# Will this change to a Trainium2 kernel pass its check?

The kernel runs 3 model parts in a row (qwen306, citri, f5) on the 8 cores of one Trainium2 chip. It is written with Tile and Bass and kept as a source tree under src/, which a build step joins into one file. The check builds it, runs it in the instruction-level simulator with the race detector on, and compares the outputs with a reference. The source before the change passes.

## The change

~~~diff
--- a/src/citri/gate.py
+++ b/src/citri/gate.py
@@ -11,7 +11,7 @@
     with Section(k, f"citri_gate{b}") as s:
         total = m = s.dve(nc.vector.tensor_reduce(out=t["pool"][:], in_=t["parts"][:].rearrange("p r f -> p f r"), axis=AX.X, op=ALU.add))
         s.sp.need(m)
-        k.stream.pump(s, fill)
+        k.stream.pump(s, fill, gentle=True)
         s.dve.need(m)
         m = s.dve(nc.vector.scalar_tensor_tensor(out=t["pool16"][:], in0=t["pool"][:], scalar=1.0 / POSITIONS, in1=c.span(f"b_down{b}"), op0=ALU.mult, op1=ALU.add))
         half = s.dve(nc.vector.tensor_scalar(out=t["lsh"][:, b, :], in0=c.span(f"ls{b}"), scalar1=0.5, scalar2=None, op0=ALU.mult))
--- a/src/citri/mix.py
+++ b/src/citri/mix.py
@@ -28,7 +28,7 @@
             warm(k, s, WARM["halo"], 4)
             s.pe.need(own)
             s.sp.need(own)
-            k.stream.pump(s, fill)
+            k.stream.pump(s, fill, gentle=True)
         u = []
         for i in range(CT):
             acc = part3(ar.bank(i // 3))[:, i % 3, :]
--- a/src/common/attend.py
+++ b/src/common/attend.py
@@ -49,16 +49,10 @@
         s.act.need(self.mixed[t])
         self.out[t] = self.collect(t, acc)
     def behind(self, t, h):
-        if h == 0:
-            if 0 <= t - 1 < len(self.keys):
-                self.normalize(t - 1)
-            if 0 <= t - 2 < len(self.keys):
-                self.bring(t - 2)
-        else:
-            if 0 <= t - 1 < len(self.keys):
-                self.turn(t - 1)
-            if 0 <= t - 2 < len(self.keys):
-                self.values(t - 2)
+        if t > 0:
+            self.turn(t - 1) if h else self.normalize(t - 1)
+        if t > 1:
+            self.values(t - 2) if h else self.bring(t - 2)
     def run(self):
         n = len(self.keys)
         for u in range(2 * n):
@@ -68,9 +62,12 @@
             self.softmax(u)
             self.behind(u // 2, u % 2)
             yield u
-        for t in (n, n + 1):
-            for h in range(2):
-                self.behind(t, h)
+        self.normalize(n - 1)
+        self.bring(n - 2)
+        self.values(n - 2)
+        self.turn(n - 1)
+        self.bring(n - 1)
+        self.values(n - 1)
         ar, last = self.k.arena, n - 1
         self.s.ends_at(self.turned[last], self.prob, self.k.consts.ident)
         self.s.ends_at(self.mixed[last], self.probT, self.v)
--- a/src/common/stream.py
+++ b/src/common/stream.py
@@ -1,6 +1,8 @@
 from src.common.arena import BF16, P, RING
 from src.common.order import Section
 SEMS = 12
+PIECE = 1024
+FLIGHT = 2
 class Item:
     def __init__(self, name, cols, parts):
         self.name, self.cols, self.parts = name, cols, parts
@@ -22,10 +24,11 @@
     def overwritten(self, item):
         end = item.at + 2 * item.cols
         return [o for o in self.order[: self.order.index(item)] if o.at < end and item.at < o.at + 2 * o.cols]
-    def fill(self, last, *after):
+    def fill(self, last, gentle=False):
         with Section(self.kit, f"stream_{last}") as s:
-            self.pump(s, last)
-    def pump(self, s, last, engines=()):
+            self.pump(s, last, gentle=gentle)
+    def pump(self, s, last, engines=(), gentle=False):
+        flight = []
         while self.issued < len(self.order):
             item = self.order[self.issued]
             self.issued += 1
@@ -34,7 +37,13 @@
                 if before.freed[0] is s:
                     s.sp.need(before.freed[1])
             for j, (view, src) in enumerate(item.parts):
-                item.mark = s.dma(item.sem, view(item.t), src, engines[j] if engines else None)
+                dst = view(item.t)
+                step = max(1, PIECE // dst.shape[-1]) if gentle and len(dst.shape) == 3 else dst.shape[1]
+                for c in range(0, dst.shape[1], step):
+                    s.sp.need(flight[-FLIGHT] if len(flight) >= FLIGHT else None)
+                    item.mark = s.dma(item.sem, dst[:, c : min(c + step, dst.shape[1])], src[:, c : min(c + step, dst.shape[1])], engines[j] if engines else None)
+                    if gentle:
+                        flight.append(item.mark)
             item.section = s
             s.ends_at(item.mark, item.t)
             if item.name == last:
--- a/src/f5/attention.py
+++ b/src/f5/attention.py
@@ -17,7 +17,7 @@
         nc.scalar.preload_act_table(ACT.Exp)
         s.ends_at(marks[0], f["hS"])
         s.ends_at(marks[-1], f["xb"], k.t["y1T"], f["mb"], f["nrm"], f["mod"], f["mod1"])
-def qkv(k, s, fill):
+def qkv(k, s):
     nc, f, c, ar = k.nc, k.f, k.consts, k.arena
     item, loaded = k.stream.use(s, "fqkv")
     warm(k, s, WARM["gather"], 7)
@@ -28,9 +28,6 @@
         for kk in range(KT):
             m = nc.tensor.matmul(ar.bank(j), w[:, kk, 128 * j : 128 * j + 128], f["hA"][:, :, kk, :], start=kk == 0, stop=kk == KT - 1)
         last = s.pe(m)
-        if j == 0:
-            s.sp.need(last)
-            k.stream.pump(s, fill)
         s.act.need(last)
         biased.append(s.act(nc.scalar.activation(f["qb"][:, j, :], ar.bank(j), ACT.Identity, bias=bias, scale=scale)))
     out = []
@@ -54,10 +51,10 @@
     s.ends_at(v, f["qb"])
     s.ends_at(out[1], f["t1"], f["t2"], f["turn"], f["cosT"], f["sinT"], f["bk8"], c.cols[2])
     return out[1], v
-def attention(k, fill):
+def attention(k):
     nc, f = k.nc, k.f
     with Section(k, "f5_attention") as s:
-        ready = qkv(k, s, fill)
+        ready = qkv(k, s)
         def scores(u, acc):
             i, h = u // 2, 64 * (u % 2)
             s.pe.need(*ready)
--- a/src/qwen306/attention.py
+++ b/src/qwen306/attention.py
@@ -1,7 +1,8 @@
 from src.common.attend import Attention
 from src.common.order import Section
-from src.qwen306.config import A_TILES, B_TILES, TILES
+from src.qwen306.config import A_TILES, B_TILES
 from src.qwen306.qkv import STEPS, Qkv
+ORDER = (0, 1, 2, 3, 7, 6, 5, 4)
 EARLY = 4
 def place_of(q, i):
     if i in A_TILES:
@@ -14,26 +15,26 @@
     with Section(k, "qwen_attention") as s:
         x = Qkv(k, s)
         def scores(u, acc):
-            i, h = u // 2, u % 2
+            i, h = ORDER[u // 2], u % 2
             n = 128 * (i + 1)
             for c0 in range(0, n, 512):
                 c1 = min(c0 + 512, n)
                 nc.tensor.matmul(acc[:, c0:c1], q["qkT"][:, h, 128 * i : 128 * i + 128], q["qkT"][:, 2, c0:c1], start=True, stop=c1 < n)
             return nc.tensor.matmul(acc[:, n - 128 : n], c.ident[:], c.mask[:], start=False, stop=True)
         def collect(t, acc):
-            dst, ns = place_of(q, t)
+            dst, ns = place_of(q, ORDER[t])
             return s.act(nc.scalar.copy(dst, acc.rearrange("p (h s t) -> p s h t", h=2, s=ns)))
         def room(u):
-            keys = x.ev_r[u // 2]
+            keys = x.ev_r[ORDER[u // 2]]
             if u < 2 * EARLY:
                 return ar.bank(7 * (u % 2)), (keys, a.exp.get(u - 2), x.ev_t[7])
             return ar.psum[u % 2], (keys, a.exp.get(u - 2), a.exp.get(u - 3), x.ev_r[7], x.ev_q[7])
-        a = Attention(k, s, [i + 1 for i in range(TILES)], q, 64, scores, collect, room, lambda u: u < 2 * EARLY or 7 in x.ev_r)
+        a = Attention(k, s, [i + 1 for i in ORDER], q, 64, scores, collect, room, lambda u: u < 2 * EARLY or 7 in x.ev_r)
         units = a.run()
         for t in range(STEPS):
-            x.step(t)
             if t >= STEPS - EARLY:
                 next(units), next(units)
+            x.step(t)
         for _ in units:
             pass
         x.close()
--- a/src/qwen306/qkv.py
+++ b/src/qwen306/qkv.py
@@ -3,7 +3,7 @@
 from src.qwen306.plan import QKV
 ALU, ACT = mybir.AluOpType, mybir.ActivationFunctionType
 STEPS = TILES + 5
-TURN_X, TURN_HEADS, PROJECT = 0, 1, 2
+TURN_X, TURN_HEADS, PROJECT = (0, 7), 1, (2, 3)
 class Qkv:
     def __init__(self, k, s):
         self.k, self.s, st = k, s, k.q["stat"]
@@ -12,10 +12,10 @@
         self.item, _ = k.stream.use(s, "wqkv")
         self.pe_t, self.ev_t, self.pe_q, self.ev_q, self.roped, self.pe_r, self.ev_r, self.rstd, self.sums, self.ee = ({} for _ in range(10))
     def step(self, t):
+        if t < TILES:
+            self.turn_x(t)
         if t == 1:
             self.scale_weights()
-        if t < TILES:
-            self.turn_x(t)
         if t == 3:
             self.rope_tables()
         if 3 <= t < TILES + 3:
@@ -26,8 +26,8 @@
             self.turn_heads(t - 5)
     def turn_x(self, i):
         nc, q, s = self.k.nc, self.k.q, self.s
-        bank = self.k.arena.bank16(TURN_X)
-        s.pe.need(self.ev_t.get(i - 1))
+        bank = self.k.arena.bank16(TURN_X[i % 2])
+        s.pe.need(self.ev_t.get(i - 2))
         for kk in range(KT):
             m = nc.tensor.transpose(bank[:, 128 * kk : 128 * kk + 128], q[f"xin{i}"][:, kk::8], self.k.consts.ident[:])
         self.pe_t[i] = s.pe(m)
@@ -62,7 +62,7 @@
         s.ends_at(self.tables, q["gain"], q["cos"], q["sin"])
     def project(self, i):
         nc, q, s = self.k.nc, self.k.q, self.s
-        acc = self.k.arena.bank(PROJECT + i % 2)
+        acc = self.k.arena.bank(PROJECT[i % 2])
         s.pe.need(self.scaled, self.ev_t[i], self.ev_q.get(i - 2))
         for name, at, n in QKV:
             s.pe.need(self.scaled_v if name == "v" else None)
--- a/src/schedule.py
+++ b/src/schedule.py
@@ -42,13 +42,13 @@
         halo.edges(k)
         halo.gather(k, x)
 def citri(k):
-    mix(k, 0, "cdown12")
-    citri_gate.gate(k, 0, "fup1")
+    mix(k, 0, "fwo0")
+    citri_gate.gate(k, 0, "fup3")
     qmlp.collect(k)
     qmlp.store(k)
     mix(k, 1, None)
     modulation(k)
-    citri_gate.gate(k, 1, "fup3")
+    citri_gate.gate(k, 1, "fdown3")
 def f5(k):
     f = k.f
     with exchange(k, f["hA"][:]) as x:
@@ -56,7 +56,7 @@
         x.all_gather(f["hA"][:].rearrange("p r k t -> p r (k t)"), f["hS"][:].rearrange("p k t -> p (k t)"), "R p f -> S p R f")
     citri_gate.turn_out(k)
     with exchange(k, f["mA"][:]) as x:
-        f5_attention.attention(k, "fdown3")
+        f5_attention.attention(k)
         x.all_to_all([(f["mA"][:], f["mS"][:])], "R p S t -> S p R t")
     citri_gate.store(k)
     with exchange(k, f["y2all"][:], stream="out") as x:
~~~

## Review

The change touches the stream pump, the attention order, the banks of turn_x and the fill names in schedule.py. This read of src/common/stream.py is to find out how items are placed, how semaphores are assigned and what the pump waits for before it issues a load.

~~~text
$ cat -n src/common/stream.py | sed -n '1,75p'
1	from src.common.arena import BF16, P, RING
2	from src.common.order import Section
3	SEMS = 12
4	class Item:
5	    def __init__(self, name, cols, parts):
6	        self.name, self.cols, self.parts = name, cols, parts
7	        self.at = self.t = self.sem = self.mark = self.section = self.freed = None
8	class Stream:
9	    def __init__(self, kit):
10	        self.kit = kit
11	        self.sems = [kit.tc.alloc_semaphore(f"ring{i}") for i in range(SEMS)]
12	        self.items, self.order, self.issued, self.head = {}, [], 0, 0
13	    def plan(self, loads):
14	        for name, cols, parts in loads:
15	            self.items[name] = item = Item(name, cols, parts)
16	            if self.head + 2 * cols > RING:
17	                self.head = 0
18	            item.at, item.sem = self.head, self.sems[len(self.order) % SEMS]
19	            item.t = self.kit.arena.at(f"w_{name}", [P, cols], BF16, item.at)
20	            self.head += (2 * cols + 31) // 32 * 32
21	            self.order.append(item)
22	    def overwritten(self, item):
23	        end = item.at + 2 * item.cols
24	        return [o for o in self.order[: self.order.index(item)] if o.at < end and item.at < o.at + 2 * o.cols]
25	    def fill(self, last, *after):
26	        with Section(self.kit, f"stream_{last}") as s:
27	            self.pump(s, last)
28	    def pump(self, s, last, engines=()):
29	        while self.issued < len(self.order):
30	            item = self.order[self.issued]
31	            self.issued += 1
32	            for before in self.overwritten(item):
33	                assert before.freed, f"{item.name} would overwrite {before.name}, still in use"
34	                if before.freed[0] is s:
35	                    s.sp.need(before.freed[1])
36	            for j, (view, src) in enumerate(item.parts):
37	                item.mark = s.dma(item.sem, view(item.t), src, engines[j] if engines else None)
38	            item.section = s
39	            s.ends_at(item.mark, item.t)
40	            if item.name == last:
41	                return item
42	    def use(self, s, name):
43	        item = self.items[name]
44	        assert item.section is not None, f"{name} is not loaded yet"
45	        return item, (item.mark if item.section is s else None)
46	    def free(self, s, name, mark):
47	        self.items[name].freed = (s, mark)
48	        s.ends_at(mark, self.items[name].t)
~~~

In stream.py items wrap in a ring of RING bytes, twelve semaphores rotate, and line 33 asserts that an overwritten item is already freed. This read of src/common/order.py is to find out what Section, need, dma and ends_at do, including the count behind a mark and how DMA increments are waited for.

~~~text
$ cat -n src/common/order.py | sed -n '1,80p'
1	from typing import NamedTuple
2	class Mark(NamedTuple):
3	    lane: object
4	    n: int
5	class Lane:
6	    def __init__(self, engine, sem):
7	        self.engine, self.sem, self.n, self.seen = engine, sem, 0, {}
8	    def __call__(self, inst):
9	        inst.then_inc(self.sem, 1)
10	        self.n += 1
11	        return Mark(self, self.n)
12	    def need(self, *marks):
13	        for m in marks:
14	            if m is not None and self.seen.get(m.lane, 0) < m.n:
15	                self.engine.wait_ge(m.lane.sem, m.n)
16	                self.seen[m.lane] = m.n
17	class Section:
18	    def __init__(self, kit, name):
19	        self.kit, self.name, nc = kit, name, kit.nc
20	        self.pe = Lane(nc.tensor, kit.sems["pe"])
21	        self.act = Lane(nc.scalar, kit.sems["act"])
22	        self.dve = Lane(nc.vector, kit.sems["dve"])
23	        self.pool = Lane(nc.gpsimd, kit.sems["pool"])
24	        self.sp = Lane(nc.sync, kit.sems["sp"])
25	        self.dmas, self.ends, self.done = {}, {}, {}
26	    def __enter__(self):
27	        self.guard = self.kit.tc.tile_critical(name=self.name, done=self.done)
28	        self.guard.__enter__()
29	        return self
30	    def dma(self, sem, out, in_, engine=None):
31	        lane = self.dmas.setdefault(id(sem), Lane(None, sem))
32	        (engine or self.kit.nc.sync).dma_start(out=out, in_=in_).then_inc(sem, 16)
33	        lane.n += 16
34	        return Mark(lane, lane.n)
35	    def ends_at(self, mark, *tensors):
36	        for t in tensors:
37	            self.ends[id(t)] = (t, mark)
38	    def __exit__(self, *exc):
39	        if exc[0] is None:
40	            for t, mark in self.ends.values():
41	                self.done.setdefault((mark.lane.sem, mark.n), []).append(t[:])
42	            for lane in (self.pe, self.act, self.dve, self.pool, self.sp, *self.dmas.values()):
43	                if lane.n:
44	                    self.done.setdefault((lane.sem, lane.n), [])
45	        return self.guard.__exit__(*exc)
~~~

In stream.py an overwritten item freed in the same section is waited for at lines 34 and 35. This read of src/schedule.py is to find out the order of the phases and which fill name each of them gives to the pump before the change.

~~~text
$ cat -n src/schedule.py | sed -n '1,80p'
1	from src.citri import gate as citri_gate
2	from src.citri import halo
3	from src.citri import plan as cplan
4	from src.citri.mix import mix
5	from src.common.arena import KEEP
6	from src.common.exchange import exchange
7	from src.f5 import attention as f5_attention
8	from src.f5 import mlp as f5_mlp
9	from src.f5 import plan as fplan
10	from src.f5.setup import modulation
11	from src.qwen306 import mlp as qmlp
12	from src.qwen306 import plan as qplan
13	from src.qwen306.attention import attention
14	from src.qwen306.oproj import own_x
15	from src.qwen306.start import start, turn_vectors, vectors
16	def plans(k):
17	    k.q, k.t, k.f = k.arena.plan(qplan.TABLE, "q"), k.arena.plan(cplan.TABLE, "c"), k.arena.plan(fplan.TABLE, "f") | k.arena.plan(fplan.KEPT, "f", KEEP)
18	    for loads in (qplan.loads, cplan.loads, fplan.loads):
19	        k.stream.plan(loads(k.ins))
20	def run(k):
21	    plans(k)
22	    qwen(k)
23	    citri(k)
24	    f5(k)
25	def qwen(k):
26	    q = k.q
27	    start(k)
28	    own_x(k)
29	    k.stream.fill("cup01")
30	    vectors(k)
31	    halves = [tuple(q[n][:, h].rearrange("p r h t -> p r (h t)") for n in ("mixA", "mixS")) for h in range(2)]
32	    with exchange(k, q["mixA"][:]) as x:
33	        attention(k)
34	        k.stream.fill("cup02")
35	        x.all_to_all(halves, "R p S f -> S p R f")
36	    turn_vectors(k)
37	    qmlp.own_pass(k)
38	    k.stream.fill("cse0")
39	    qmlp.partner_pass(k)
40	    with exchange(k, k.t["eA"][:]) as x:
41	        qmlp.finish(k)
42	        halo.edges(k)
43	        halo.gather(k, x)
44	def citri(k):
45	    mix(k, 0, "cdown12")
46	    citri_gate.gate(k, 0, "fup1")
47	    qmlp.collect(k)
48	    qmlp.store(k)
49	    mix(k, 1, None)
50	    modulation(k)
51	    citri_gate.gate(k, 1, "fup3")
52	def f5(k):
53	    f = k.f
54	    with exchange(k, f["hA"][:]) as x:
55	        f5_attention.enter(k)
56	        x.all_gather(f["hA"][:].rearrange("p r k t -> p r (k t)"), f["hS"][:].rearrange("p k t -> p (k t)"), "R p f -> S p R f")
57	    citri_gate.turn_out(k)
58	    with exchange(k, f["mA"][:]) as x:
59	        f5_attention.attention(k, "fdown3")
60	        x.all_to_all([(f["mA"][:], f["mS"][:])], "R p S t -> S p R t")
61	    citri_gate.store(k)
62	    with exchange(k, f["y2all"][:], stream="out") as x:
63	        f5_mlp.mlp(k)
64	        x.to_zero(f["y2all"][:], f["y2n"][:])
65	    f5_mlp.store(k)
~~~

In order.py each lane counts from zero per Section and a DMA adds 16 to its item semaphore; schedule.py gave the fill names. This read of src/common/attend.py is to find out how normalize, turn, bring and values depend on each other.

~~~text
$ cat -n src/common/attend.py | sed -n '1,80p'
1	from src.common.softmax import RowStats, exp_rows, normalize
2	class Attention:
3	    def __init__(self, k, s, keys, tensors, stats, scores, collect, room=None, ahead=lambda u: True):
4	        self.k, self.s, self.keys = k, s, keys
5	        self.prob, self.probT, self.v, self.stat = (tensors[n] for n in ("prob", "probT", "V", "stat"))
6	        self.emit, self.collect, self.room, self.ahead = scores, collect, room or self.pairs, ahead
7	        self.rows = RowStats(self.stat[:, stats:], 2 * len(keys))
8	        self.score, self.exp, self.norm, self.turned, self.back, self.mixed, self.out, self.acc = ({} for _ in range(8))
9	    def p(self, u):
10	        return self.prob[:, u // 2 % 2, u % 2, 0 : 128 * self.keys[u // 2]]
11	    def pairs(self, u):
12	        return self.k.arena.psum[u % 2], (self.exp.get(u - 2),)
13	    def scores(self, u):
14	        self.acc[u], ready = self.room(u)
15	        self.s.pe.need(*ready)
16	        self.score[u] = self.s.pe(self.emit(u, self.acc[u]))
17	    def softmax(self, u):
18	        acc = self.acc[u][:, 0 : 128 * self.keys[u // 2]]
19	        self.exp[u] = exp_rows(self.k, self.s, self.rows, u, acc, self.p(u), self.score[u], self.turned.get(u // 2 - 2))
20	    def normalize(self, t):
21	        self.norm[t] = normalize(self.k, self.s, self.rows, 2 * t, [self.p(2 * t), self.p(2 * t + 1)], [self.exp[2 * t], self.exp[2 * t + 1]])
22	    def turn(self, t):
23	        s, chunks = self.s, []
24	        s.pe.need(self.norm[t])
25	        for b in range(0, self.keys[t], 4):
26	            bank = self.k.arena.bank16(4 + b // 4)
27	            s.pe.need(*(self.back[o][b // 4] for o in (t - 1, t - 2) if o in self.back and len(self.back[o]) > b // 4))
28	            for kt in range(b, min(b + 4, self.keys[t])):
29	                for h in range(2):
30	                    at = 256 * (kt - b) + 128 * h
31	                    m = self.k.nc.tensor.transpose(bank[:, at : at + 128], self.prob[:, t % 2, h, 128 * kt : 128 * kt + 128], self.k.consts.ident[:])
32	            chunks.append(s.pe(m))
33	        self.turned[t], self.chunks = chunks[-1], chunks
34	    def bring(self, t):
35	        nc, s, self.back[t] = self.k.nc, self.s, []
36	        for b in range(0, self.keys[t], 4):
37	            on_dve = b == 0 and (t % 2 == 1 or self.keys[t] > 6)
38	            mover = s.dve if on_dve else s.act
39	            mover.need(self.chunks[b // 4], self.mixed.get(t - 2))
40	            end = min(b + 4, self.keys[t])
41	            dst, src = self.probT[:, t % 2, 256 * b : 256 * end], self.k.arena.bank16(4 + b // 4)[:, 0 : 256 * (end - b)]
42	            self.back[t].append(mover(nc.vector.tensor_copy(dst, src) if on_dve else nc.scalar.copy(dst, src)))
43	    def values(self, t):
44	        s, acc = self.s, self.k.arena.bank(6)[:, 0:256]
45	        s.pe.need(*self.back[t], self.out.get(t - 1))
46	        for kt in range(self.keys[t]):
47	            m = self.k.nc.tensor.matmul(acc, self.v[:, kt, :], self.probT[:, t % 2, 256 * kt : 256 * kt + 256], start=kt == 0, stop=kt == self.keys[t] - 1)
48	        self.mixed[t] = s.pe(m)
49	        s.act.need(self.mixed[t])
50	        self.out[t] = self.collect(t, acc)
51	    def behind(self, t, h):
52	        if h == 0:
53	            if 0 <= t - 1 < len(self.keys):
54	                self.normalize(t - 1)
55	            if 0 <= t - 2 < len(self.keys):
56	                self.bring(t - 2)
57	        else:
58	            if 0 <= t - 1 < len(self.keys):
59	                self.turn(t - 1)
60	            if 0 <= t - 2 < len(self.keys):
61	                self.values(t - 2)
62	    def run(self):
63	        n = len(self.keys)
64	        for u in range(2 * n):
65	            for v in (u, u + 1):
66	                if v < 2 * n and v not in self.score and (v == u or self.ahead(v)):
67	                    self.scores(v)
68	            self.softmax(u)
69	            self.behind(u // 2, u % 2)
70	            yield u
71	        for t in (n, n + 1):
72	            for h in range(2):
73	                self.behind(t, h)
74	        ar, last = self.k.arena, n - 1
75	        self.s.ends_at(self.turned[last], self.prob, self.k.consts.ident)
76	        self.s.ends_at(self.mixed[last], self.probT, self.v)
77	        self.s.ends_at(self.norm[last], self.stat)
78	        self.s.ends_at(self.exp[2 * n - 1], ar.psum[0], ar.psum[1])
79	        self.s.ends_at(self.mixed[last], ar.psum[2])
80	        self.s.ends_at(self.out[last], ar.psum[3])
~~~

This read of src/qwen306/qkv.py is to find out which engine evacuates each turn_x bank and which marks the steps wait for, since turn_x would alternate banks 0 and 7.

~~~text
$ cat -n src/qwen306/qkv.py | sed -n '1,80p'
1	from concourse import mybir
2	from src.qwen306.config import D, EPS, HEAD, KT, SCALE, TILES
3	from src.qwen306.plan import QKV
4	ALU, ACT = mybir.AluOpType, mybir.ActivationFunctionType
5	STEPS = TILES + 5
6	TURN_X, TURN_HEADS, PROJECT = 0, 1, 2
7	class Qkv:
8	    def __init__(self, k, s):
9	        self.k, self.s, st = k, s, k.q["stat"]
10	        self.ssx, self.ex, self.rx, self.eex = (st[:, 8 * i : 8 * i + 8] for i in range(4))
11	        self.ssh = st[:, 32:56].rearrange("p (i h) -> p i h", h=3)
12	        self.item, _ = k.stream.use(s, "wqkv")
13	        self.pe_t, self.ev_t, self.pe_q, self.ev_q, self.roped, self.pe_r, self.ev_r, self.rstd, self.sums, self.ee = ({} for _ in range(10))
14	    def step(self, t):
15	        if t == 1:
16	            self.scale_weights()
17	        if t < TILES:
18	            self.turn_x(t)
19	        if t == 3:
20	            self.rope_tables()
21	        if 3 <= t < TILES + 3:
22	            self.project(t - 3)
23	        if 4 <= t < TILES + 4:
24	            self.norm(t - 4)
25	        if t >= 5:
26	            self.turn_heads(t - 5)
27	    def turn_x(self, i):
28	        nc, q, s = self.k.nc, self.k.q, self.s
29	        bank = self.k.arena.bank16(TURN_X)
30	        s.pe.need(self.ev_t.get(i - 1))
31	        for kk in range(KT):
32	            m = nc.tensor.transpose(bank[:, 128 * kk : 128 * kk + 128], q[f"xin{i}"][:, kk::8], self.k.consts.ident[:])
33	        self.pe_t[i] = s.pe(m)
34	        s.dve.need(self.pe_t[i], self.pe_q.get(i - 4))
35	        self.ev_t[i] = s.dve(nc.vector.tensor_copy(q["xT"][:, i % 4].rearrange("p k n -> p (k n)"), bank))
36	        s.act.need(self.rstd.get(i - 1))
37	        a = s.act(nc.scalar.activation(q["junkx"][:], q[f"xin{i}"][:], ACT.Square, accum_out=self.ssx[:, i : i + 1]))
38	        col = lambda ap: ap[:, i : i + 1]
39	        s.pool.need(a)
40	        a = s.pool(nc.gpsimd.tensor_scalar(out=col(self.ex), in0=col(self.ssx), scalar1=1.0 / D, scalar2=EPS, op0=ALU.mult, op1=ALU.add))
41	        s.pool.need(a)
42	        self.ee[i] = s.pool(nc.gpsimd.tensor_scalar(out=col(self.eex), in0=col(self.ex), scalar1=EPS, scalar2=None, op0=ALU.mult))
43	        self.rstd[i] = s.pool(nc.gpsimd.tensor_tensor(out=col(self.rx), in0=col(self.ex), in1=self.k.consts.minus_half[:], op=ALU.pow))
44	    def scale_weights(self):
45	        nc, q, s = self.k.nc, self.k.q, self.s
46	        for name, at, n in QKV:
47	            for kk in range(KT):
48	                w, g = self.item.t[:, 8 * at + n * kk : 8 * at + n * kk + n], q["ga"][:, kk : kk + 1]
49	                if name == "v":
50	                    self.scaled_v = s.act(nc.scalar.activation(w, w, ACT.Copy, scale=g))
51	                else:
52	                    self.scaled = s.dve(nc.vector.tensor_scalar(out=w, in0=w, scalar1=g, scalar2=None, op0=ALU.mult))
53	        s.ends_at(self.scaled, q["ga"])
54	    def rope_tables(self):
55	        nc, q, s = self.k.nc, self.k.q, self.s
56	        for kind in range(2):
57	            wide = lambda e: q["gain"][:, 128 * kind + e : 128 * kind + e + 64].unsqueeze(1).to_broadcast([128, 8, 64])
58	            for e in (0, 64):
59	                nc.vector.tensor_tensor(out=q["ropeA"][:, :, kind, e : e + 64], in0=q["cos"][:], in1=wide(e), op=ALU.mult)
60	            nc.vector.scalar_tensor_tensor(out=q["ropeB"][:, :, kind, 0:64], in0=q["sin"][:], scalar=-1.0, in1=wide(64), op0=ALU.mult, op1=ALU.mult)
61	            self.tables = s.dve(nc.vector.tensor_tensor(out=q["ropeB"][:, :, kind, 64:128], in0=q["sin"][:], in1=wide(0), op=ALU.mult))
62	        s.ends_at(self.tables, q["gain"], q["cos"], q["sin"])
63	    def project(self, i):
64	        nc, q, s = self.k.nc, self.k.q, self.s
65	        acc = self.k.arena.bank(PROJECT + i % 2)
66	        s.pe.need(self.scaled, self.ev_t[i], self.ev_q.get(i - 2))
67	        for name, at, n in QKV:
68	            s.pe.need(self.scaled_v if name == "v" else None)
69	            for kk in range(KT):
70	                m = nc.tensor.matmul(acc[:, at : at + n], q["xT"][:, i % 4, kk, :], self.item.t[:, 8 * at + n * kk : 8 * at + n * kk + n], start=kk == 0, stop=kk == KT - 1)
71	        self.pe_q[i] = s.pe(m)
72	        s.act.need(self.pe_q[i], self.roped.get(i - 2), self.ev_q.get(i - 2))
73	        s.act(nc.scalar.copy(q["qk"][:, i % 2, :], acc[:, 0:384]))
74	        for h in range(3):
75	            self.sums[i] = s.act(nc.scalar.activation(q["junk"][:, i % 2, 128 * h : 128 * h + 128], acc[:, 128 * h : 128 * h + 128], ACT.Square, accum_out=self.ssh[:, i, h : h + 1]))
76	        s.act.need(self.rstd[i])
77	        self.ev_q[i] = s.act(nc.scalar.activation(q["V"][:, i, :], acc[:, 384:512], ACT.Identity, scale=self.rx[:, i : i + 1]))
78	    def norm(self, i):
79	        nc, q, s = self.k.nc, self.k.q, self.s
80	        s.dve.need(self.sums[i], self.ee[i])
~~~

Banks 0 and 7 are named in the change both for turn_x and for early attention units. This read of src/qwen306/attention.py is to find out what the room and scores functions wait for and where the loop places units against steps.

~~~text
$ cat -n src/qwen306/attention.py | sed -n '1,50p'
1	from src.common.attend import Attention
2	from src.common.order import Section
3	from src.qwen306.config import A_TILES, B_TILES, TILES
4	from src.qwen306.qkv import STEPS, Qkv
5	EARLY = 4
6	def place_of(q, i):
7	    if i in A_TILES:
8	        j = 2 * (i - 3)
9	        return q["mixS"][:, 0, j : j + 2, :, :], 2
10	    j = 16 * B_TILES.index(i)
11	    return q["mixS"][:, 1, :, :, j : j + 16], 8
12	def attention(k):
13	    nc, q, c, ar = k.nc, k.q, k.consts, k.arena
14	    with Section(k, "qwen_attention") as s:
15	        x = Qkv(k, s)
16	        def scores(u, acc):
17	            i, h = u // 2, u % 2
18	            n = 128 * (i + 1)
19	            for c0 in range(0, n, 512):
20	                c1 = min(c0 + 512, n)
21	                nc.tensor.matmul(acc[:, c0:c1], q["qkT"][:, h, 128 * i : 128 * i + 128], q["qkT"][:, 2, c0:c1], start=True, stop=c1 < n)
22	            return nc.tensor.matmul(acc[:, n - 128 : n], c.ident[:], c.mask[:], start=False, stop=True)
23	        def collect(t, acc):
24	            dst, ns = place_of(q, t)
25	            return s.act(nc.scalar.copy(dst, acc.rearrange("p (h s t) -> p s h t", h=2, s=ns)))
26	        def room(u):
27	            keys = x.ev_r[u // 2]
28	            if u < 2 * EARLY:
29	                return ar.bank(7 * (u % 2)), (keys, a.exp.get(u - 2), x.ev_t[7])
30	            return ar.psum[u % 2], (keys, a.exp.get(u - 2), a.exp.get(u - 3), x.ev_r[7], x.ev_q[7])
31	        a = Attention(k, s, [i + 1 for i in range(TILES)], q, 64, scores, collect, room, lambda u: u < 2 * EARLY or 7 in x.ev_r)
32	        units = a.run()
33	        for t in range(STEPS):
34	            x.step(t)
35	            if t >= STEPS - EARLY:
36	                next(units), next(units)
37	        for _ in units:
38	            pass
39	        x.close()
40	        s.ends_at(a.score[15], q["qkT"], c.mask)
41	        s.ends_at(a.out[7], q["mixS"])
~~~

The lines of attend.py and qkv.py show ev_t on DVE alone and waits on marks emitted earlier; bring reads self.chunks of the latest turn, and the new tail calls bring of n-2 before turn of n-1. This read of src/qwen306/qkv.py is to find out the writers of banks 1 to 3 and the close.

~~~text
$ cat -n src/qwen306/qkv.py | sed -n '78,120p'
78	    def norm(self, i):
79	        nc, q, s = self.k.nc, self.k.q, self.s
80	        s.dve.need(self.sums[i], self.ee[i])
81	        r = self.ssh[:, i, :]
82	        m = s.dve(nc.vector.tensor_scalar(out=r, in0=r, scalar1=1.0 / HEAD, scalar2=self.eex[:, i : i + 1], op0=ALU.mult, op1=ALU.add))
83	        s.pool.need(m)
84	        ready = s.pool(nc.gpsimd.tensor_tensor(out=r, in0=r, in1=self.k.consts.minus_half[:].to_broadcast([128, 3]), op=ALU.pow))
85	        s.dve.need(self.tables)
86	        qk, t1, t2, rop = (q[n][:, i % 2, :] for n in ("qk", "t1", "t2", "rop"))
87	        a, b = q["ropeA"][:, i], q["ropeB"][:, i]
88	        for h0, h1, kind in ((0, 2, 0), (2, 3, 1)):
89	            cut = lambda ap, c0, c1: ap.rearrange("p (h e) -> p h e", e=128)[:, h0:h1, c0:c1]
90	            wide = lambda ap, c0, c1: ap[:, kind : kind + 1, c0:c1].to_broadcast([128, h1 - h0, c1 - c0])
91	            nc.vector.tensor_tensor(out=cut(t1, 0, 128), in0=cut(qk, 0, 128), in1=wide(a, 0, 128), op=ALU.mult)
92	            nc.vector.tensor_tensor(out=cut(t2, 0, 64), in0=cut(qk, 64, 128), in1=wide(b, 0, 64), op=ALU.mult)
93	            m = s.dve(nc.vector.tensor_tensor(out=cut(t2, 64, 128), in0=cut(qk, 0, 64), in1=wide(b, 64, 128), op=ALU.mult))
94	        s.dve.need(m, self.pe_r.get(i - 2))
95	        m = s.dve(nc.vector.tensor_tensor(out=rop, in0=t1, in1=t2, op=ALU.add))
96	        s.dve.need(m, ready)
97	        for h in range(3):
98	            x, extra = rop[:, 128 * h : 128 * h + 128], dict(op1=ALU.mult) if h == 2 else {}
99	            m = s.dve(nc.vector.tensor_scalar(out=x, in0=x, scalar1=r[:, h : h + 1], scalar2=SCALE if h == 2 else None, op0=ALU.mult, **extra))
100	        self.roped[i] = m
101	    def turn_heads(self, i):
102	        nc, q, s = self.k.nc, self.k.q, self.s
103	        bank = self.k.arena.bank16(TURN_HEADS)[:, 0:384]
104	        s.pe.need(self.roped[i], self.ev_r.get(i - 1))
105	        for h in range(3):
106	            m = nc.tensor.transpose(bank[:, 128 * h : 128 * h + 128], q["rop"][:, i % 2, 128 * h : 128 * h + 128], self.k.consts.ident[:])
107	        self.pe_r[i] = s.pe(m)
108	        s.dve.need(self.pe_r[i])
109	        self.ev_r[i] = s.dve(nc.vector.tensor_copy(q["qkT"][:, :, 128 * i : 128 * i + 128], bank.rearrange("p (h n) -> p h n", h=3)))
110	    def close(self):
111	        q, s = self.k.q, self.s
112	        self.k.stream.free(s, "wqkv", self.pe_q[7])
113	        for i in range(TILES):
114	            s.ends_at(self.roped[i], q[f"xin{i}"])
115	        s.ends_at(self.pe_q[7], q["xT"])
116	        s.ends_at(self.roped[7], *(q[n] for n in ("qk", "ropeA", "ropeB", "t1", "t2", "junk", "junkx")), self.k.consts.minus_half)
117	        s.ends_at(self.pe_r[7], q["rop"])
~~~

qkv.py shows project using banks 2 and 3, read by ACT. The ring places items by their column counts in plan order. This read of src/citri/plan.py is to find out the loads of citri, with column counts, view shapes and source shapes, since the change slices dimension 1 of both.

~~~text
$ cat -n src/citri/plan.py | sed -n '1,60p'
1	from src.citri.config import EDGE
2	from src.common.arena import BF16, F32, P
3	TABLE = {
4	    "dg0": (53760, [P, 30, 128], BF16),
5	    "dg1": (61440, [P, 30, 128], BF16),
6	    "xc0": (4096, [P, 6, 96], BF16),
7	    "xc1": (5248, [P, 6, 96], BF16),
8	    "eS": (6400, [P, 2, EDGE], BF16),
9	    "eA": (6624, [P, 18, EDGE], BF16),
10	    "uf": (8576, [P, 6, 92], F32),
11	    "cen": (10784, [P, 6, 92], F32),
12	    "sq": (12992, [P, 6, 92], BF16),
13	    "nrm": (14112, [P, 6, 92], F32),
14	    "h": (70144, [P, 6, 92], BF16),
15	    "hid": (71264, [P, 12, 92], BF16),
16	    "yb": (16384, [P, 6, 92], F32),
17	    "x1": (18592, [P, 6, 92], F32),
18	    "sums": (20800, [P, 3, 12], F32),
19	    "sums16": (20960, [P, 12], BF16),
20	    "part": (20992, [P, 6], F32),
21	    "parts": (21024, [P, 8, 6], F32),
22	    "pool": (21216, [P, 6], F32),
23	    "pool16": (21248, [P, 6], BF16),
24	    "z16": (21280, [P, 1], BF16),
25	    "gate": (21312, [P, 6], F32),
26	    "lsh": (21344, [P, 2, 6], F32),
27	    "rs": (21408, [P, 1], F32),
28	    "diag": (21440, [P, 92], F32),
29	    "y1T": (21824, [P, 6, 88], BF16),
30	    "y1n": (22880, [P, 768], BF16),
31	    "y1all": (24416, [P, 8, 768], BF16),
32	}
33	def loads(ins):
34	    def cut(k):
35	        return lambda t: t[:, 0:3072].rearrange("p (k n) -> p k n", k=k)
36	    def rows(w):
37	        return w.rearrange("(k p) n -> p k n", p=P)
38	    out = []
39	    for b in (0, 1):
40	        for j in range(3):
41	            out.append((f"cup{b}{j}", 3072, [(cut(6), rows(ins[f"citri_w_up{b}"][:, 512 * j : 512 * (j + 1)]))]))
42	        for j in range(3):
43	            out.append((f"cdown{b}{j}", 3072, [(cut(4), rows(ins[f"citri_w_down{b}"][512 * j : 512 * (j + 1), :]))]))
44	        out.append((f"cse{b}", 1344, [
45	            (lambda t: t[:, 0:576].rearrange("p (k n) -> p k n", k=6), rows(ins[f"citri_w_sq{b}"])),
46	            (lambda t: t[0:96, 576:1344], ins[f"citri_w_ex{b}"][:, :]),
47	        ]))
48	    return out
~~~

The pump's count of 16 per DMA is known from order.py line 33. The gentle pump waits at 16 while two loads on one semaphore are in flight, a possible semaphore race. This grep in docs is to find out what is said of two DMAs in flight on one semaphore and of a wait that partial increments can meet.

~~~text
$ grep -rnE 'partial|in flight|semaphore race|SemaphoreRace|same semaphore|one semaphore|16 increments|each of the 16' docs
(library or docs, not printed)
~~~

The docs grep pointed to engines/05-dma-engines.md line 152. This read there is to find out when a count below the total proves a DMA landed.

~~~text
$ cat -n docs/trainium-docs/engines/05-dma-engines.md | sed -n '138,165p'
(library or docs, not printed)
~~~

05-dma-engines.md states that with two DMAs in flight on one semaphore a count of 16 can be met before the first landed. The detector's exact rule was not printed, so it stays likely.

## Verdict

1. The gentle pump cuts a load into pieces, each adding 16 to the same item.sem (stream.py, order.py lines 30 to 34). Before, no wait stood between loads of one item; readers waited for its last mark.
2. Now SP waits for flight[-2] before the third piece. For cup10 (dst [128, 6, 512], step 1024 // 512 = 2) there are pieces at 0, 2 and 4. The wait is for 16 while two pieces, 16 + 16, can be in flight on one semaphore. 05-dma-engines.md line 152 says increments of the second can meet that count. Nothing separates them: this weighs most and likely fires in mix 0.
3. Banks: turn_x alternates 0 and 7; ev_t is on DVE (qkv.py line 35), and early scores wait for ev_t[7] (attention.py line 29). Units from 8 on wait for ev_r[7] and ev_q[7]. Closed.
4. Order: at step t unit tile t - 9 needs ev_r[t - 9], set at step t - 4. The tail keeps bring(n-2) ahead of turn(n-1), which overwrites chunks. Closed.
5. The simulator's exact rule stayed unread.

Forecast: semaphore race.

## The check

~~~text
tile_stack_qwen306_citri_f5.py: 30 modules, 1538 lines
E   concourse.bass_interp.WorkerRaceCondition: Worker process crashed during simulation: 1 (exit code 1), 2 (exit code 1), 3 (exit code 1), 4 (exit code 1), 5 (exit code 1), 6 (exit code 1), 7 (exit code 1), 8 (exit code 1)
E   Worker 1 raised bass_rust.SemaphoreRace: SP (I-3445) waits for semaphore $130 ring9 >= 32, which can be met by SP (I-3442) (incremented it to 32) and also by SP (I-3443) (incremented it to 48): on hardware the wait may pass after either.
E   (The other workers' errors are in this exception's `raised`, and on stderr.)
1 failed
~~~

## Finding the cause

The output answers the question: the simulator reports SP waiting for ring9 >= 32, with I-3442 raising it to 32 and I-3443 to 48. This read of the changed src/common/stream.py is to find out the exact lines of the gentle wait and of the DMA issue that follows it.

~~~text
$ cat -n src/common/stream.py | sed -n '20,60p'
20	            item.at, item.sem = self.head, self.sems[len(self.order) % SEMS]
21	            item.t = self.kit.arena.at(f"w_{name}", [P, cols], BF16, item.at)
22	            self.head += (2 * cols + 31) // 32 * 32
23	            self.order.append(item)
24	    def overwritten(self, item):
25	        end = item.at + 2 * item.cols
26	        return [o for o in self.order[: self.order.index(item)] if o.at < end and item.at < o.at + 2 * o.cols]
27	    def fill(self, last, gentle=False):
28	        with Section(self.kit, f"stream_{last}") as s:
29	            self.pump(s, last, gentle=gentle)
30	    def pump(self, s, last, engines=(), gentle=False):
31	        flight = []
32	        while self.issued < len(self.order):
33	            item = self.order[self.issued]
34	            self.issued += 1
35	            for before in self.overwritten(item):
36	                assert before.freed, f"{item.name} would overwrite {before.name}, still in use"
37	                if before.freed[0] is s:
38	                    s.sp.need(before.freed[1])
39	            for j, (view, src) in enumerate(item.parts):
40	                dst = view(item.t)
41	                step = max(1, PIECE // dst.shape[-1]) if gentle and len(dst.shape) == 3 else dst.shape[1]
42	                for c in range(0, dst.shape[1], step):
43	                    s.sp.need(flight[-FLIGHT] if len(flight) >= FLIGHT else None)
44	                    item.mark = s.dma(item.sem, dst[:, c : min(c + step, dst.shape[1])], src[:, c : min(c + step, dst.shape[1])], engines[j] if engines else None)
45	                    if gentle:
46	                        flight.append(item.mark)
47	            item.section = s
48	            s.ends_at(item.mark, item.t)
49	            if item.name == last:
50	                return item
51	    def use(self, s, name):
52	        item = self.items[name]
53	        assert item.section is not None, f"{name} is not loaded yet"
54	        return item, (item.mark if item.section is s else None)
55	    def free(self, s, name, mark):
56	        self.items[name].freed = (s, mark)
57	        s.ends_at(mark, self.items[name].t)
~~~

The printed output gives worker 1's race on ring9 only, while eight workers raised. This grep in check.log is to find out which races the other workers report and whether the log adds source lines for the wait and the two increments.

~~~text
$ grep -rnE 'SemaphoreRace|stream.py|ring[0-9]+|RaceCondition' check.log
29:bass_rust.SemaphoreRace: SP (I-3445) waits for semaphore $130 ring9 >= 32, which can be met by SP (I-3442) (incremented it to 32) and also by SP (I-3443) (incremented it to 48): on hardware the wait may pass after either.
43:bass_rust.SemaphoreRace: SP (I-3445) waits for semaphore $130 ring9 >= 32, which can be met by SP (I-3442) (incremented it to 32) and also by SP (I-3443) (incremented it to 48): on hardware the wait may pass after either.
57:bass_rust.SemaphoreRace: SP (I-3445) waits for semaphore $130 ring9 >= 32, which can be met by SP (I-3442) (incremented it to 32) and also by SP (I-3443) (incremented it to 48): on hardware the wait may pass after either.
71:bass_rust.SemaphoreRace: SP (I-3445) waits for semaphore $130 ring9 >= 32, which can be met by SP (I-3442) (incremented it to 32) and also by SP (I-3443) (incremented it to 48): on hardware the wait may pass after either.
85:bass_rust.SemaphoreRace: SP (I-3445) waits for semaphore $130 ring9 >= 32, which can be met by SP (I-3442) (incremented it to 32) and also by SP (I-3443) (incremented it to 48): on hardware the wait may pass after either.
99:bass_rust.SemaphoreRace: SP (I-3445) waits for semaphore $130 ring9 >= 32, which can be met by SP (I-3442) (incremented it to 32) and also by SP (I-3443) (incremented it to 48): on hardware the wait may pass after either.
113:bass_rust.SemaphoreRace: SP (I-3445) waits for semaphore $130 ring9 >= 32, which can be met by SP (I-3442) (incremented it to 32) and also by SP (I-3443) (incremented it to 48): on hardware the wait may pass after either.
127:bass_rust.SemaphoreRace: SP (I-3445) waits for semaphore $130 ring9 >= 32, which can be met by SP (I-3442) (incremented it to 32) and also by SP (I-3443) (incremented it to 48): on hardware the wait may pass after either.
141:E   concourse.bass_interp.WorkerRaceCondition: Worker process crashed during simulation: 1 (exit code 1), 2 (exit code 1), 3 (exit code 1), 4 (exit code 1), 5 (exit code 1), 6 (exit code 1), 7 (exit code 1), 8 (exit code 1)
142:E   Worker 1 raised bass_rust.SemaphoreRace: SP (I-3445) waits for semaphore $130 ring9 >= 32, which can be met by SP (I-3442) (incremented it to 32) and also by SP (I-3443) (incremented it to 48): on hardware the wait may pass after either.
~~~

The log shows the same race on ring9 for each of the eight workers, and line 43 of stream.py is the wait: it names the older of two DMAs that share item.sem. The call is to find out whether a wait for the full issued count, made once per pair of pieces, removes the race and lets the outputs match.

The message names an SP wait for ring9 >= 32 that I-3442 (to 32) and I-3443 (to 48) can both meet. Line 44 of stream.py puts each piece of an item on the one item.sem, adding 16 each. Line 43, added by the change, waits for flight[-2] before a third piece. One piece ends at 32 and a second at 48. Both are already issued when SP waits for the first, and engine completions of the second can fill the count to 32 before the first has landed.

~~~diff
--- a/src/common/stream.py
+++ b/src/common/stream.py
@@ -40,7 +40,7 @@
                 dst = view(item.t)
                 step = max(1, PIECE // dst.shape[-1]) if gentle and len(dst.shape) == 3 else dst.shape[1]
                 for c in range(0, dst.shape[1], step):
-                    s.sp.need(flight[-FLIGHT] if len(flight) >= FLIGHT else None)
+                    s.sp.need(*(reversed(flight[-FLIGHT:]) if len(flight) % FLIGHT == 0 else ()))
                     item.mark = s.dma(item.sem, dst[:, c : min(c + step, dst.shape[1])], src[:, c : min(c + step, dst.shape[1])], engines[j] if engines else None)
                     if gentle:
                         flight.append(item.mark)
~~~

The kernel likely passes. SP issues two pieces, then waits for the newer mark first; an older mark on the same lane is skipped through seen, and one on another semaphore is the full count of its item. Each wait then covers the whole issued count of its semaphore.

~~~text
tile_stack_qwen306_citri_f5.py: 30 modules, 1538 lines
Relative error of output 0 in the simulator: 2.984e-03
Relative error of output 1 in the simulator: 3.466e-03
Relative error of output 2 in the simulator: 4.301e-03
1 passed
~~~

## Why

In the changed src/common/stream.py, line 44 issues every piece of an item on the one item.sem, and each piece adds 16 (order.py, line 32). Line 43 waited for flight[-2], the older of the last two pieces, when the newer one was already issued. The check raised SemaphoreRace: the SP wait for ring9 >= 32 could be met by I-3442, which raised it to 32, and by I-3443, which raised it to 48. The patch replaced line 43 alone: after each pair, SP waits for the newer mark first, and seen skips an older mark on the same lane. That version passed.

In these runs, the pump's wait for an earlier piece failed with a later piece already issued on the same semaphore; waiting for the newest mark first held, as did the source without waits between pieces.

Read before the verdict: src/common/stream.py:1-75, src/common/order.py:1-80, src/schedule.py:1-80, src/common/attend.py:1-80, src/qwen306/qkv.py:1-80, src/qwen306/attention.py:1-50, src/qwen306/qkv.py:78-120, src/citri/plan.py:1-60, docs/trainium-docs/engines/05-dma-engines.md:138-165.
